# Will this change to a Trainium2 kernel pass its check?

The kernel runs 4 model parts in a row (eva02, gmlpl, whispd, pythia410) on the 8 cores of one Trainium2 chip. It is written with Tile and Bass and kept as a source tree under src/, which a build step joins into one file. The check builds it, runs it in the instruction-level simulator with the race detector on, and compares the outputs with a reference. The source before the change passes.

## The change

~~~diff
--- a/src/common/columns.py
+++ b/src/common/columns.py
@@ -29,6 +29,15 @@
         return t
     def turn(self, env, ident, s):
         return self.turn_dve(env, s, self.turn_pe(env, ident, s))
+    def piece(self, env, ident, s, bank):
+        ps = env.arena.bank16(bank, self.n)
+        t = s.pe(env.nc.tensor.transpose(ps, self.rows[:], ident[:self.n, :self.n]))
+        yield
+        wait(env.nc.scalar, t)
+        u = s.act(env.nc.scalar.copy(self.cols[:], ps))
+        s.keep(t, ident, self.rows)
+        s.keep(u, self.cols)
+        return u
     def block(self, name, n):
         return self.cols[:, self.first[name]:self.first[name] + n]
     def __call__(self, name, j=0, rows=None):
--- a/src/eva02/ffn.py
+++ b/src/eva02/ffn.py
@@ -2,7 +2,7 @@
 from concourse.mybir import ActivationFunctionType as Act
 from src.common import shared_stats
 from src.common.section import wait
-from src.common.warm import prime, warm
+from src.common.warm import BANK, prime
 from src.eva02 import config as c
 class Gate:
     def __init__(self, env, s, p, k, w, pair_of, free=None):
@@ -25,7 +25,7 @@
         first, *rest = self.pair_of
         self.part(first, kt)
         for i in rest:
-            for j in (kt,) if kt < c.KT - 2 else (c.KT - 2, c.KT - 1) if kt == c.KT - 1 else ():
+            for j in (kt,) if kt < c.KT - 4 else range(c.KT - 4, c.KT) if kt == c.KT - 1 else ():
                 self.part(i, j)
     def silu(self, i):
         nc, p, s = self.env.nc, self.p, self.s
@@ -58,7 +58,9 @@
     def finish(self, s):
         self.gate.s = s
         st = self.gate.multiply(self.i, None)
-        s.keep(shared_stats.turn_out(self.env, s, self.k, self.w.hst, self.w.st_rows, 6, st), self.env.arena.pairs[3])
+        t = s.used[BANK] = shared_stats.turn_out(self.env, s, self.k, self.w.hst, self.w.st_rows, BANK, st, s.used.get(BANK))
+        s.keep(t, *self.env.arena.homes([BANK]))
+        return st
 def normalize(env, s, w, mv_ready):
     wait(env.nc.vector, mv_ready)
     for i in range(w.n):
--- a/src/eva02/steps.py
+++ b/src/eva02/steps.py
@@ -107,9 +107,6 @@
     with Section(env, "eva_gate_last") as s:
         last.start(s)
         env.rank_on(env.nc.vector)
-def finish_last(env, last):
-    with Section(env, "eva_gate_out") as s:
-        last.finish(s)
 def gate_and_sums(env, k, p, pair):
     w = p.w["b"]
     with Section(env, "eva_gate_a") as s:
--- a/src/gmlpl/project.py
+++ b/src/gmlpl/project.py
@@ -3,18 +3,22 @@
 from src.gmlpl import config as c
 class GateHalf:
     def __init__(self, env, s, p, k, w):
-        self.env, self.s, self.p, self.w, self.done = env, s, p, w, [None, None]
-        for i in range(w.n):
-            env.nc.tensor.matmul(env.arena.bank(i, c.CH), lhsT=k.ones[:], rhs=p.bv[:], start=True, stop=False)
-        s.keep(s.now("pe"), k.ones)
+        self.env, self.s, self.p, self.k, self.w, self.done = env, s, p, k, w, [None, None]
+    def biases(self):
+        for i in range(self.w.n):
+            mm = self.env.nc.tensor.matmul(self.env.arena.bank(i, c.CH), lhsT=self.k.ones[:], rhs=self.p.bv[:], start=True, stop=False)
+        self.s.keep(self.s.pe(mm), self.k.ones)
+    def part(self, i, kt):
+        p, w = self.p, self.w
+        mm = self.env.nc.tensor.matmul(self.env.arena.bank(i, c.CH), lhsT=w.ht[:, kt, i * 128:(i + 1) * 128], rhs=p.win[:, kt, 1, :], start=False, stop=kt == c.KT - 1)
+        if kt == c.KT - 1:
+            self.done[i] = self.s.pe(mm)
+            self.s.keep(self.done[i], p.bv, w.ht, p.win)
     def block(self, kt, ready=None):
-        nc, p, w = self.env.nc, self.p, self.w
-        wait(nc.tensor, ready)
-        for i in range(w.n):
-            mm = nc.tensor.matmul(self.env.arena.bank(i, c.CH), lhsT=w.ht[:, kt, i * 128:(i + 1) * 128], rhs=p.win[:, kt, 1, :], start=False, stop=kt == c.KT - 1)
-            if kt == c.KT - 1:
-                self.done[i] = self.s.pe(mm)
-                self.s.keep(self.done[i], p.bv, w.ht, p.win)
+        wait(self.env.nc.tensor, ready)
+        self.part(0, kt)
+        for j in (kt,) if kt < c.KT - 3 else range(c.KT - 3, c.KT) if kt == c.KT - 1 else ():
+            self.part(1, j)
     def activate(self):
         nc, p, w, s = self.env.nc, self.p, self.w, self.s
         for i, tile in enumerate(w.tiles):
--- a/src/gmlpl/spatial.py
+++ b/src/gmlpl/spatial.py
@@ -12,12 +12,13 @@
             tr = nc.tensor.transpose(ps[:, (i - j) * 128:(i - j + 1) * 128], p.wpos[:, i, j * 128:(j + 1) * 128], k.ident[:])
         wait(nc.scalar, s.pe(tr))
         done.append(s.act(nc.scalar.copy(p.wt[:, j, j * 128:], ps)))
+        s.keep(done[-1], p.wt, *env.arena.homes([banks[j % len(banks)]]))
+    s.keep(s.now("pe"), p.wpos, k.ident)
+def mask_positions(env, s, p):
+    for j in range(c.TILES):
         diag = p.wt[:, j, j * 128:(j + 1) * 128]
-        wait(nc.gpsimd, done[-1])
-        t = s.pool(nc.gpsimd.affine_select(out=diag, in_=diag, pattern=[[1, 128]], compare_op=Alu.is_ge, fill=0.0, base=0, channel_multiplier=-1))
-    s.keep(s.now("pe"), p.wpos, k.ident)
+        t = s.pool(env.nc.gpsimd.affine_select(out=diag, in_=diag, pattern=[[1, 128]], compare_op=Alu.is_ge, fill=0.0, base=0, channel_multiplier=-1))
     s.keep(t, p.wt)
-    return done
 def norm_gate(env, s, p, w, ready):
     nc = env.nc
     wait(nc.vector, ready)
--- a/src/gmlpl/steps.py
+++ b/src/gmlpl/steps.py
@@ -5,30 +5,24 @@
 from src.common.warm import prime, warm
 from src.gmlpl import config as c
 from src.gmlpl import output, project, spatial
-def ahead(env, k, p):
-    pairs = env.arena.pairs
-    with Section(env, "gmlp_ahead") as s:
-        t = p.cols.turn(env, k.ident, s)
-        s.keep(t, pairs[3], p.cols.cols)
-        done = spatial.turn_positions(env, s, p, k, (2, 3))
-        s.keep(done[-2:], pairs[1])
-def project_in(env, k, p, wave, idle=0, main=True):
+def project_in(env, k, p, wave, beside):
     w, pairs = p.w[wave], env.arena.pairs
     with Section(env, f"gmlp_in_{wave}") as s:
-        warm(env, s, k, idle)
         prime(env, s, k, Act.Gelu_apprx_tanh)
         v = project.GateHalf(env, s, p, k, w)
-        env.fill.put(s, 1)
-        ready = turn_slots(env, s, k, w.rows, w.ht, (4, 5, 6), p.cols, "g_a", "b_a", (1, 3, 5), v.block)
+        used = []
+        def ahead():
+            v.biases()
+            used.append(beside(s))
+        ready = turn_slots(env, s, k, w.rows, w.ht, (4, 5, 6), p.cols, "g_a", "b_a", (1, 3, 5), v.block, extra=ahead)
         s.keep(ready, p.cols.cols)
-        s.keep(ready[-3:], pairs[2], pairs[3])
         st = v.activate()
+        spatial.turn_positions(env, s, p, k, (2, 3, 4, 5), [ready, used])
         t = shared_stats.turn_out(env, s, k, w.vst, w.st_rows, 6, st, ready)
         s.keep(t, pairs[3])
-        if main:
-            s.keep(project.main_half(env, s, p, w, (2, 3, 4), ready), pairs[1], pairs[2])
 def project_main(env, k, p, wave):
     with Section(env, f"gmlp_main_{wave}") as s:
+        spatial.mask_positions(env, s, p)
         s.keep(project.main_half(env, s, p, p.w[wave], (2, 3, 4)), *env.arena.pairs[1:3])
 def norm_gate(env, k, p, wave):
     w = p.w[wave]
--- a/src/schedule.py
+++ b/src/schedule.py
@@ -43,24 +43,21 @@
     wload.source(env, w, stream)
     eload.second(env, e, stream)
     eva.project(env, k, e, pipe)
-    Source(env, w, k, env.fill)
+    Source(env, w, k, env.fill, (e.cols2, w.cols, g.cols))
     eload.third(env, e, stream)
     wload.small(env, w, stream)
-    wload.attention_weights(env, w, stream)
     with meet(env, "a", ea.land[:]) as m:
         eva.attend(env, pipe, 4, turn_over=True)
         m.scatter(ea.part[:], a=16)
     gload.win(env, g, stream, after=ea.land)
     k.select(env)
-    eva.attend(env, pipe, 2)
-    eva.columns(env, k, e.cols2, w.cols)
     with meet(env, "a", *[r[:] for r in ea.rows]) as m:
-        eva.attend(env, pipe, 1)
+        eva.attend(env, pipe, 3)
         eva.own_rows(env, k, e, pipe)
         for part in ea.xn:
             m.gather(part[:], SPREAD, a=16)
     gload.rows(env, g, stream, after=ea.rows[-1])
-    gload.wout(env, g, stream)
+    wload.attention_weights(env, w, stream)
     with meet(env, "b", eb.land[:]) as m:
         eva.attend(env, pipe)
         m.scatter(eb.part[:], a=16)
@@ -75,22 +72,20 @@
     with meet(env, "a", ea.land[:]) as m:
         eva.down(env, k, e, "a")
         m.scatter(ea.part[:], a=16)
-    wload.ffn_weights(env, w, stream, after=ea.land)
     eva.gate_and_seeds(env, k, e, 1)
+    gload.wout(env, g, stream, after=eb.ht)
     with meet(env, "a", *[r[:] for r in ga.rows], env.y0[0:2]) as m:
         eva.finish(env, k, e, "a", 1, OwnNorm(env, ga))
         for part in ga.xn:
             m.gather(part[:], SPREAD, a=16)
         m.gather(ea.out[:], TO_DRAM, a=16)
-    last = LastSlot(env, e, k, eb, 0)
+    last = LastSlot(env, e, k, eb, 1)
     with meet(env, "b", eb.st_all[:]) as m:
         eva.gate(env, k, e, "b", [1], (0, 2))
         eva.gate_last(env, last)
-        gmlp.ahead(env, k, g)
-        eva.finish_last(env, last)
+        gmlp.project_in(env, k, g, "a", last.finish)
         m.gather(eb.st_rows[:], STATS)
     with meet(env, "a", ga.st_all[:]) as m:
-        gmlp.project_in(env, k, g, "a", main=False)
         m.gather(ga.st_rows[:], STATS)
     wenter.residual_rows(env, w)
     eva.store(env, ea)
@@ -113,7 +108,8 @@
         whisp.self_norm(env, k, w)
         m.scatter(eb.part[:, 0:2, :], a=16)
         whisp.self_attend(env, k, w)
-        pload.keys(env, q, stream, pcache.CHUNKS[:3], after=w.ht)
+        wload.ffn_weights(env, w, stream, after=w.ht)
+        pload.keys(env, q, stream, pcache.CHUNKS[:3])
         m.gather(w.mix[:], STATS)
     down.rest(env.fill)
     enter = Enter(env, g, k, gb)
--- a/src/whispd/source.py
+++ b/src/whispd/source.py
@@ -2,10 +2,12 @@
 from src.common.section import wait
 from src.whispd import config as c
 class Source:
-    def __init__(self, env, p, k, fill):
+    def __init__(self, env, p, k, fill, columns):
         self.env, self.nc, self.p, self.k = env, env.nc, p, k
         for kt in range(c.KT):
             fill.add(lambda s, bank, kt=kt: self.turn(s, bank, kt))
+        for cols in columns:
+            fill.add(lambda s, bank, cols=cols: cols.piece(env, k.ident, s, bank))
         for g, halves in ((0, (0,)), (0, (1,)), (1, (0, 1))):
             fill.add(lambda s, bank, g=g, halves=halves: self.keys(s, bank, g, halves), needs=halves == (0,))
         for i in range(c.ST):
~~~

## Review

The diff replaces gmlp.ahead and eva.finish_last in src/schedule.py with gmlp.project_in called with last.finish, and moves several weight loads. This look asks which loads and phases stand around these places, and in what order.

~~~text
$ cat -n src/schedule.py | sed -n '1,80p'
1	from concourse import mybir
2	from concourse.mybir import dt
3	from src.common.constants import Constants
4	from src.common.env import Env
5	from src.common.exchange import SPREAD, STATS, meet
6	from src.common.stream import Stream
7	from src.common.warm import Fill
8	from src.eva02 import config as ec
9	from src.eva02 import load as eload
10	from src.eva02 import steps as eva
11	from src.eva02.attention import Pipeline
12	from src.eva02.ffn import LastSlot, normalize
13	from src.eva02.pieces import Pieces as EvaPieces
14	from src.eva02.plan import Plan as EvaPlan
15	from src.gmlpl import config as gc
16	from src.gmlpl import load as gload
17	from src.gmlpl import steps as gmlp
18	from src.gmlpl.enter import OwnNorm
19	from src.gmlpl.output import own_rows
20	from src.gmlpl.pieces import Enter, Pieces as GmlpPieces
21	from src.gmlpl.plan import Plan as GmlpPlan
22	from src.pythia410 import cache as pcache
23	from src.pythia410 import config as pc
24	from src.pythia410 import load as pload
25	from src.pythia410 import steps as pythia
26	from src.pythia410.plan import Plan as PythiaPlan
27	from src.whispd import config as wc
28	from src.whispd import enter as wenter
29	from src.whispd import load as wload
30	from src.whispd import steps as whisp
31	from src.whispd.plan import Plan as WhispPlan
32	from src.whispd.source import Source
33	ZONES = (("const", 1792), ("front", 43520), ("main", 22528), ("wave_a", 33920), ("wave_b", 44288), ("side", 58496), ("link", 8192))
34	ORDERED = {mybir.EngineType.PE, mybir.EngineType.Activation, mybir.EngineType.DVE, mybir.EngineType.Pool}
35	TO_DRAM = "R (b a) d -> S b (R a) d"
36	def program(env, k, stream, e, g, w, q):
37	    ea, eb, ga, gb = e.w["a"], e.w["b"], g.w["a"], g.w["b"]
38	    pipe = Pipeline(env, e, k, 2)
39	    e.cols2.clear(env)
40	    w.cols.clear(env)
41	    eload.first(env, e, stream)
42	    wload.mask(env, w)
43	    wload.source(env, w, stream)
44	    eload.second(env, e, stream)
45	    eva.project(env, k, e, pipe)
46	    Source(env, w, k, env.fill)
47	    eload.third(env, e, stream)
48	    wload.small(env, w, stream)
49	    wload.attention_weights(env, w, stream)
50	    with meet(env, "a", ea.land[:]) as m:
51	        eva.attend(env, pipe, 4, turn_over=True)
52	        m.scatter(ea.part[:], a=16)
53	    gload.win(env, g, stream, after=ea.land)
54	    k.select(env)
55	    eva.attend(env, pipe, 2)
56	    eva.columns(env, k, e.cols2, w.cols)
57	    with meet(env, "a", *[r[:] for r in ea.rows]) as m:
58	        eva.attend(env, pipe, 1)
59	        eva.own_rows(env, k, e, pipe)
60	        for part in ea.xn:
61	            m.gather(part[:], SPREAD, a=16)
62	    gload.rows(env, g, stream, after=ea.rows[-1])
63	    gload.wout(env, g, stream)
64	    with meet(env, "b", eb.land[:]) as m:
65	        eva.attend(env, pipe)
66	        m.scatter(eb.part[:], a=16)
67	    with meet(env, "a", ea.st_all[:]) as m:
68	        eva.gate_and_sums(env, k, e, 2)
69	        m.gather(ea.st_rows[:], STATS)
70	    eva.low(env, e, "a")
71	    with meet(env, "b", eb.rows[0][:]) as m:
72	        eva.own_norm(env, k, e, "b", 2)
73	        m.gather(eb.xn[0][:], SPREAD, a=16)
74	    eva.pieces(env, 3, (7, 6, 0))
75	    with meet(env, "a", ea.land[:]) as m:
76	        eva.down(env, k, e, "a")
77	        m.scatter(ea.part[:], a=16)
78	    wload.ffn_weights(env, w, stream, after=ea.land)
79	    eva.gate_and_seeds(env, k, e, 1)
80	    with meet(env, "a", *[r[:] for r in ga.rows], env.y0[0:2]) as m:
~~~

Lines 49, 63 and 78 hold three loads that the change moves, and line 56 the columns step that becomes fill pieces. The callers of project_in stand further down. This look asks what runs after line 80, and who calls project_in and project_main there.

~~~text
$ cat -n src/schedule.py | sed -n '80,159p'
80	    with meet(env, "a", *[r[:] for r in ga.rows], env.y0[0:2]) as m:
81	        eva.finish(env, k, e, "a", 1, OwnNorm(env, ga))
82	        for part in ga.xn:
83	            m.gather(part[:], SPREAD, a=16)
84	        m.gather(ea.out[:], TO_DRAM, a=16)
85	    last = LastSlot(env, e, k, eb, 0)
86	    with meet(env, "b", eb.st_all[:]) as m:
87	        eva.gate(env, k, e, "b", [1], (0, 2))
88	        eva.gate_last(env, last)
89	        gmlp.ahead(env, k, g)
90	        eva.finish_last(env, last)
91	        m.gather(eb.st_rows[:], STATS)
92	    with meet(env, "a", ga.st_all[:]) as m:
93	        gmlp.project_in(env, k, g, "a", main=False)
94	        m.gather(ga.st_rows[:], STATS)
95	    wenter.residual_rows(env, w)
96	    eva.store(env, ea)
97	    wload.output_weights(env, w, stream, "o", after=ga.st_all)
98	    pload.down(env, q, stream, 0)
99	    gmlp.project_main(env, k, g, "a")
100	    eva.collect_hidden(env, k, e, "b")
101	    down = EvaPieces(env, e, k, eb)
102	    down.down(env.fill)
103	    with meet(env, "a", w.land[:, 0, :], ga.land[:], w.xb[:], env.y1[0:2], eb.land[:, 0:2, :], w.mg[:]) as m:
104	        gmlp.mix(env, k, g, lambda s: normalize(env, s, eb, None))
105	        m.scatter(g.part3[:], whisp.TO_OWNERS, a=wc.OWN)
106	        gmlp.partials(env, k, g)
107	        m.scatter(ga.part[:], a=16)
108	        whisp.enter_rows(env, k, w, g.bout, 1)
109	        m.gather(w.y1[:], whisp.TO_ALL)
110	        eva.pieces(env, 2, (7, 5))
111	        gmlp.finish(env, k, g, "a", ea.out, 1)
112	        m.gather(ga.out[:], TO_DRAM, a=16)
113	        whisp.self_norm(env, k, w)
114	        m.scatter(eb.part[:, 0:2, :], a=16)
115	        whisp.self_attend(env, k, w)
116	        pload.keys(env, q, stream, pcache.CHUNKS[:3], after=w.ht)
117	        m.gather(w.mix[:], STATS)
118	    down.rest(env.fill)
119	    enter = Enter(env, g, k, gb)
120	    with meet(env, "a", gb.rows[0][:], w.pays[:]) as m:
121	        norm = OwnNorm(env, gb)
122	        eva.finish(env, k, e, "b", 2, norm)
123	        whisp.cross_enter(env, k, w, lambda s: norm.apply(s, eb.out, None))
124	        m.gather(gb.xn[0][:], SPREAD, a=16)
125	        whisp.cross_attend(env, k, w)
126	        m.scatter(w.pay[:], "R (S a) n -> S a R n", a=wc.OWN)
127	    wload.output_weights(env, w, stream, "co", after=w.mixt)
128	    pload.keys(env, q, stream, pcache.CHUNKS[3:])
129	    pload.down(env, q, stream, 1)
130	    pload.attention_weights(env, q, stream, after=w.pays)
131	    with meet(env, "a", w.xn[:], gb.st_all[:]) as m:
132	        whisp.join(env, k, w, enter)
133	        m.gather(w.xn2[:], whisp.TO_ALL)
134	        m.gather(gb.st_rows[:], STATS)
135	    pload.up(env, q, stream)
136	    pload.values(env, q, stream, 1, after=w.xn)
137	    pload.bias_rows(env, q, stream)
138	    gmlp.store(env, ga)
139	    eva.columns(env, k, q.cols)
140	    pythia.turn_keys(env, k, q, pcache.CHUNKS[:3], warmers=3)
141	    with meet(env, "a", w.land[:, 0, :], eb.land[:, 2:3, :], w.y[:]) as m:
142	        whisp.feed_forward(env, k, w, lambda s: pcache.clear(env, s, q))
143	        m.scatter(w.pd[:], whisp.TO_OWNERS, a=wc.OWN)
144	        m.scatter(eb.part[:, 2:3, :], a=16)
145	        whisp.seed_finish(env, k, w)
146	        gmlp.norm_gate(env, k, g, "b")
147	        pythia.turn_keys(env, k, q, pcache.CHUNKS[3:], (4, 5), (0, 1, 2))
148	        whisp.finish(env, k, w)
149	        m.gather(w.y2own[:], whisp.TO_ALL)
150	    pload.values(env, q, stream, 0, after=w.y)
151	    with meet(env, "b", env.y0[2:5]) as m:
152	        eva.finish_rest(env, k, e, 1)
153	        m.gather(eb.out[:], TO_DRAM, a=16)
154	    pcache.tables(env, q)
155	    GmlpPieces(env, g, k, gb).output(env.fill)
156	    eva.pieces(env, 3)
157	    with meet(env, "a", gb.land[:], q.land[:, 0, :], env.y1[2:4], q.y[:]) as m:
158	        pythia.tokens(env, k, q, w.y)
159	        eva.pieces(env, len(env.fill.left))
~~~

Lines 93 to 99 show project_in and project_main called for wave a in schedule.py; for wave b, gb is handed to Enter at line 119 and to GmlpPieces at line 155. The change now queues the turning of e.cols2, w.cols and g.cols in env.fill. This look asks where these columns are loaded and turned, who uses fill.put, and where turn_slots and homes are defined.

~~~text
$ grep -rnE 'cols2|cols\.(rows|load|clear|turn|cols|put|add)|fill\.(put|add|left|take)|def (homes|bank16|bank|keep|now|turn_slots|turn_out|put)|eva\.pieces|\.cols = ' src
src/gmlpl/project.py:40:    s.keep(used[-1], w.u, p.cols.cols)
src/gmlpl/plan.py:27:        self.cols = Columns(env, a["link"], "g", 6, vec)
src/gmlpl/steps.py:11:        t = p.cols.turn(env, k.ident, s)
src/gmlpl/steps.py:12:        s.keep(t, pairs[3], p.cols.cols)
src/gmlpl/steps.py:21:        env.fill.put(s, 1)
src/gmlpl/steps.py:23:        s.keep(ready, p.cols.cols)
src/gmlpl/steps.py:47:        env.fill.put(s, 3, (7, 3, 2))
src/gmlpl/pieces.py:10:            env.fill.add(lambda s, bank, kt=kt: self.turn(s, bank, kt))
src/gmlpl/pieces.py:12:            env.fill.add(lambda s, bank, i=i: self.gate(s, bank, i), needs=i == 0)
src/gmlpl/pieces.py:14:            env.fill.add(lambda s, bank, m=m: self.main(s, bank, m))
src/gmlpl/pieces.py:27:        s.keep(u, w.ht, p.cols.cols)
src/gmlpl/pieces.py:53:        s.keep(u, w.u, p.cols.cols)
src/gmlpl/pieces.py:68:            fill.add(lambda s, bank, m=m: self.mix(s, bank, m))
src/gmlpl/pieces.py:71:                fill.add(lambda s, bank, i=i, h=h: self.partial(s, bank, i, h), needs=i + h == 0)
src/gmlpl/load.py:17:    stream.load([(p.wpos, p.wpos[:], s("gmlpl_w_pos0").rearrange("(i p) n -> p i n", p=128))], small, p.cols.loads(), after=after)
src/schedule.py:39:    e.cols2.clear(env)
src/schedule.py:40:    w.cols.clear(env)
src/schedule.py:56:    eva.columns(env, k, e.cols2, w.cols)
src/schedule.py:74:    eva.pieces(env, 3, (7, 6, 0))
src/schedule.py:110:        eva.pieces(env, 2, (7, 5))
src/schedule.py:156:    eva.pieces(env, 3)
src/schedule.py:159:        eva.pieces(env, len(env.fill.left))
src/common/warm.py:24:    def put(self, s, n=1, banks=(BANK,), hold=False):
src/common/section.py:11:    def now(self):
src/common/section.py:53:    def now(self, name):
src/common/section.py:55:    def keep(self, ticks, *tensors):
src/common/arena.py:35:    def homes(self, banks):
src/common/arena.py:37:    def bank(self, i, n=512, rows=128):
src/common/arena.py:39:    def bank16(self, i, n=1024, rows=128):
src/common/rows.py:4:def turn_slots(env, s, k, rows, dst, banks, cols, gain, bias, on_act, follow, lag=2, extra=None, free=None):
src/common/columns.py:11:        self.cols = zone.take(f"{prefix}_cols", [128, n], F32)
src/common/shared_stats.py:3:def turn_out(env, s, k, st, rows, bank, ready, free=None):
src/whispd/source.py:8:            fill.add(lambda s, bank, kt=kt: self.turn(s, bank, kt))
src/whispd/source.py:10:            fill.add(lambda s, bank, g=g, halves=halves: self.keys(s, bank, g, halves), needs=halves == (0,))
src/whispd/source.py:12:            fill.add(lambda s, bank, i=i: self.values(s, bank, i))
src/whispd/source.py:37:        s.keep(u, p.ckt[g], p.cols.cols)
src/whispd/plan.py:42:        self.cols = Columns(env, a["side"], "w", 7, vec)
src/whispd/steps.py:19:        env.fill.put(s, len(env.fill.left), (7, 5))
src/whispd/steps.py:42:        env.fill.put(s, 2, (7, 5))
src/whispd/steps.py:54:        env.fill.put(s, 2, (7, 6))
(81 lines in all)
~~~

The diff gives the finish of the last gate slot the bank BANK through s.used and arena.homes, both met in src/eva02/ffn.py. This look asks how the gate orders its blocks, and what start and finish wait on.

~~~text
$ cat -n src/eva02/ffn.py | sed -n '1,75p'
1	from concourse.mybir import AluOpType as Alu
2	from concourse.mybir import ActivationFunctionType as Act
3	from src.common import shared_stats
4	from src.common.section import wait
5	from src.common.warm import prime, warm
6	from src.eva02 import config as c
7	class Gate:
8	    def __init__(self, env, s, p, k, w, pair_of, free=None):
9	        self.env, self.s, self.p, self.k, self.w, self.pair_of, self.done = env, s, p, k, w, pair_of, {}
10	    def biases(self):
11	        for pair in self.pair_of.values():
12	            for g in range(2):
13	                mm = self.env.nc.tensor.matmul(self.env.arena.pair(pair, c.FF)[:, g, :], lhsT=self.k.ones[:], rhs=self.p.bgu[:, g, :], start=True, stop=False)
14	        self.s.keep(self.s.pe(mm), self.k.ones)
15	    def part(self, i, kt):
16	        nc, p, w = self.env.nc, self.p, self.w
17	        ps = self.env.arena.pair(self.pair_of[i], c.FF)
18	        for g in range(2):
19	            mm = nc.tensor.matmul(ps[:, g, :], lhsT=w.ht[:, kt, i * 128:(i + 1) * 128], rhs=p.wgu[:, kt, g, :], start=False, stop=kt == c.KT - 1)
20	        if kt == c.KT - 1:
21	            self.done[i] = self.s.pe(mm)
22	            self.s.keep(self.done[i], w.ht, p.wgu, p.bgu)
23	    def block(self, kt, ready=None):
24	        wait(self.env.nc.tensor, ready)
25	        first, *rest = self.pair_of
26	        self.part(first, kt)
27	        for i in rest:
28	            for j in (kt,) if kt < c.KT - 2 else (c.KT - 2, c.KT - 1) if kt == c.KT - 1 else ():
29	                self.part(i, j)
30	    def silu(self, i):
31	        nc, p, s = self.env.nc, self.p, self.s
32	        wait(nc.scalar, self.done.get(i))
33	        t = s.act(nc.scalar.activation(out=p.silu[i % 2][:], in_=self.env.arena.pair(self.pair_of[i], c.FF)[:, 0, :], func=Act.Silu))
34	        s.keep(t, p.silu[i % 2])
35	        return t
36	    def multiply(self, i, silu):
37	        nc, p, w, s = self.env.nc, self.p, self.w, self.s
38	        ps = self.env.arena.pair(self.pair_of[i], c.FF)
39	        wait(nc.vector, silu)
40	        hid = s.dve(nc.vector.tensor_tensor(out=w.hid[:, i, :], in0=ps[:, 1, :], in1=p.silu[i % 2][:], op=Alu.mult))
41	        wait(nc.vector, hid)
42	        st = s.dve(nc.vector.bn_stats(out=w.hst[:, i, :], in_=w.hid[:, i, :]))
43	        s.keep(hid, self.env.arena.pairs[self.pair_of[i]], p.silu[i % 2])
44	        s.keep(st, w.hid, w.hst)
45	        return st
46	    def activate(self, i):
47	        return self.multiply(i, self.silu(i))
48	class LastSlot:
49	    def __init__(self, env, p, k, w, pair):
50	        self.env, self.p, self.k, self.w, self.pair, self.i = env, p, k, w, pair, w.n - 1
51	    def start(self, s):
52	        self.gate = Gate(self.env, s, self.p, self.k, self.w, {self.i: self.pair})
53	        self.gate.biases()
54	        for kt in range(c.KT):
55	            self.gate.block(kt)
56	        prime(self.env, s, self.k, Act.Silu)
57	        s.keep([self.gate.done[self.i], self.gate.silu(self.i)], self.env.arena.pairs[self.pair])
58	    def finish(self, s):
59	        self.gate.s = s
60	        st = self.gate.multiply(self.i, None)
61	        s.keep(shared_stats.turn_out(self.env, s, self.k, self.w.hst, self.w.st_rows, 6, st), self.env.arena.pairs[3])
62	def normalize(env, s, w, mv_ready):
63	    wait(env.nc.vector, mv_ready)
64	    for i in range(w.n):
65	        t = s.dve(env.nc.vector.tensor_scalar(out=w.hid[:, i, :], in0=w.hid[:, i, :], scalar1=w.mv[:, i, 0:1], scalar2=w.mv[:, i, 1:2], op0=Alu.subtract, op1=Alu.mult))
66	    s.keep(t, w.mv, w.hid)
67	    return t
68	def norm_hidden(env, s, p, k, w, mv_ready, banks, free=None):
69	    nc, a = env.nc, env.arena
70	    t = normalize(env, s, w, mv_ready)
71	    wait(nc.tensor, t, free)
72	    ready = []
73	    for j in range(c.FFK):
74	        ps = a.bank16(banks[j], w.n * 128, c.FFW)
75	        for i in range(w.n):
~~~

ffn.py lines 51 to 61 show silu of the last slot in one section and its multiply in another, with None as wait, so the section decides that order. LastSlot moves from pair 0 to 1. This look asks what Section does on opening, closing, keep, now and used.

~~~text
$ cat -n src/common/section.py | sed -n '1,80p'
1	from collections import namedtuple
2	Tick = namedtuple("Tick", "line n")
3	class Line:
4	    def __init__(self, tc, name, step=1):
5	        self.sem, self.step, self.n = tc.alloc_semaphore(name), step, 0
6	    def mark(self, inst):
7	        inst.then_inc(self.sem, self.step)
8	        self.n += self.step
9	        return Tick(self, self.n)
10	    @property
11	    def now(self):
12	        return Tick(self, self.n)
13	def flat(ticks):
14	    for t in ticks:
15	        if isinstance(t, (list, tuple)) and not isinstance(t, Tick):
16	            yield from flat(t)
17	        elif t is not None:
18	            yield t
19	def wait(engine, *ticks):
20	    top = {}
21	    for t in flat(ticks):
22	        if t.n > top.get(t.line, 0):
23	            top[t.line] = t.n
24	    for line, n in top.items():
25	        engine.wait_ge(line.sem, n)
26	class Section:
27	    def __init__(self, env, name):
28	        self.env, self.name, self.done = env, name, {}
29	        self.lines, self.kept, self.used, self.primed = env.lines, {}, {}, None
30	    def __enter__(self):
31	        for line in self.lines.values():
32	            line.n = 0
33	        self.guard = self.env.tc.tile_critical(name=self.name, done=self.done)
34	        self.guard.__enter__()
35	        return self
36	    def __exit__(self, *error):
37	        if error[0] is None:
38	            self.env.fill.settle(self)
39	            for (_, line), (ap, n) in self.kept.items():
40	                self.done.setdefault((line.sem, n), []).append(ap)
41	            for line in self.lines.values():
42	                if line.n:
43	                    self.done.setdefault((line.sem, line.n), [])
44	        return self.guard.__exit__(*error)
45	    def pe(self, inst):
46	        return self.lines["pe"].mark(inst)
47	    def act(self, inst):
48	        return self.lines["act"].mark(inst)
49	    def dve(self, inst):
50	        return self.lines["dve"].mark(inst)
51	    def pool(self, inst):
52	        return self.lines["pool"].mark(inst)
53	    def now(self, name):
54	        return self.lines[name].now
55	    def keep(self, ticks, *tensors):
56	        for tick in flat([ticks]):
57	            for tensor in tensors:
58	                key = tensor.name, tick.line
59	                if tick.n > self.kept.get(key, (None, 0))[1]:
60	                    self.kept[key] = tensor[:], tick.n
~~~

The grep points to turn_slots at src/common/rows.py line 4, with an extra argument that now carries the gate biases and last.finish. This look asks where extra is called and which waits stand before and after it.

~~~text
$ cat -n src/common/rows.py | sed -n '1,50p'
1	from concourse.mybir import AluOpType as Alu
2	from concourse.mybir import ActivationFunctionType as Act
3	from src.common.section import wait
4	def turn_slots(env, s, k, rows, dst, banks, cols, gain, bias, on_act, follow, lag=2, extra=None, free=None):
5	    nc, n, kts, width = env.nc, rows[0].shape[1], dst.shape[1], rows[0].shape[2]
6	    ready = []
7	    for kt in range(kts):
8	        ps = env.arena.bank16(banks[kt % len(banks)], n * 128)
9	        wait(nc.tensor, free if kt < len(banks) else ready[kt - len(banks)])
10	        for b in range(n):
11	            part, at = divmod(kt * 128, width)
12	            tr = nc.tensor.transpose(ps[:, b * 128:(b + 1) * 128], rows[part][:, b, at:at + 128], k.ident[:])
13	        t = s.pe(tr)
14	        if kt == lag and extra:
15	            extra()
16	        if kt >= lag:
17	            follow(kt - lag, ready[kt - lag])
18	        g, o = cols(gain, kt), cols(bias, kt)
19	        if kt in on_act:
20	            wait(nc.scalar, t)
21	            ready.append(s.act(nc.scalar.activation(out=dst[:, kt, :], in_=ps, func=Act.Identity, scale=g, bias=o)))
22	        else:
23	            wait(nc.vector, t)
24	            ready.append(s.dve(nc.vector.tensor_scalar(out=dst[:, kt, :], in0=ps, scalar1=g, scalar2=o, op0=Alu.mult, op1=Alu.add)))
25	    s.keep(t, *rows, k.ident)
26	    for kt in range(kts - lag, kts):
27	        follow(kt, ready[kt])
28	    return ready
~~~

The grep points to Fill.put at src/common/warm.py line 24 and shows pieces queued by fill.add. The new cols pieces yield once and the last slot uses BANK. This look asks how put orders pieces, banks and s.used.

~~~text
$ cat -n src/common/warm.py | sed -n '1,70p'
1	from src.common.section import wait
2	BANK = 7
3	def warm(env, s, k, n):
4	    if not n:
5	        return None
6	    from_ident = k.ident[:].unsqueeze(1).to_broadcast([128, 4, 128])
7	    wait(env.nc.tensor, s.used.get(BANK))
8	    for _ in range(n):
9	        mm = env.nc.tensor.matmul(env.arena.bank(BANK), lhsT=k.ident[:], rhs=from_ident, start=True, stop=True)
10	    t = s.pe(mm)
11	    s.keep(t, k.ident, *env.arena.homes([BANK]))
12	    return t
13	def prime(env, s, k, func):
14	    wait(env.nc.scalar, s.primed)
15	    s.primed = s.act(env.nc.scalar.activation(out=k.prime[:], in_=k.ones[:, :1], func=func))
16	    s.keep(s.primed, k.prime, k.ones)
17	class Fill:
18	    def __init__(self, env):
19	        self.env, self.first, self.left, self.held = env, [], [], []
20	    def add(self, work, needs=False):
21	        self.left.append((work, needs))
22	    def urge(self, work):
23	        self.first.append((work, False))
24	    def put(self, s, n=1, banks=(BANK,), hold=False):
25	        found = bool(self.first or self.left)
26	        for i in range(min(n, len(self.first) + len(self.left))):
27	            bank = banks[i % len(banks)]
28	            work, needs = (self.first or self.left).pop(0)
29	            self.settle(s, None if needs else bank)
30	            wait(self.env.nc.tensor, *(s.used.values() if needs else [s.used.get(bank)]))
31	            body = work(s, bank)
32	            next(body)
33	            self.held.append((bank, body))
34	            if not hold:
35	                self.settle(s, bank)
36	        return found
37	    def settle(self, s, bank=None):
38	        for held in [h for h in self.held if bank in (None, h[0])]:
39	            self.held.remove(held)
40	            try:
41	                next(held[1])
42	            except StopIteration as stop:
43	                s.used[held[0]] = stop.value
44	                s.keep(stop.value, *self.env.arena.homes([held[0]]))
~~~

section.py shows per-section counts and kept tiles; rows.py lines 14 to 15 run extra at kt equal to lag, after that transpose; warm.py sets BANK to 7, and put takes up to n queued pieces, one by default. The grep named gmlpl/load.py line 17 for the rows of g.cols. This look asks which schedule call that load belongs to, since the piece must not run first.

~~~text
$ cat -n src/gmlpl/load.py | sed -n '1,40p'
1	from concourse import bass
2	from src.gmlpl import config as c
3	def by_k(ap):
4	    return ap.rearrange("(k p) n -> p k n", p=128)
5	def win(env, p, stream, after=None):
6	    s, me = env.src, env.rank_on(env.nc.sync)
7	    stream.load([(p.win, p.win[:, :, i, :], by_k(s("gmlpl_w_in0")[:, bass.ds(me * c.CH + i * c.INNER, c.CH)])) for i in (1, 0)], after=after)
8	def rows(env, p, stream, after=None):
9	    s, me = env.src, env.rank_on(env.nc.sync)
10	    small = [
11	        (p.bv, p.bv[:], env.ins["gmlpl_b_in0"][bass.ds(me * c.CH + c.INNER, c.CH)].unsqueeze(0)),
12	        (p.bpos, p.bpos[:], s("gmlpl_b_pos0").rearrange("a b -> b a")),
13	        (p.bout, p.bout[:], s("gmlpl_b_out0").unsqueeze(0)),
14	        (p.gs, p.gs[:], s("gmlpl_g_s0").partition_broadcast(128)),
15	        (p.bs, p.bs[:], s("gmlpl_b_s0").partition_broadcast(128)),
16	    ]
17	    stream.load([(p.wpos, p.wpos[:], s("gmlpl_w_pos0").rearrange("(i p) n -> p i n", p=128))], small, p.cols.loads(), after=after)
18	def wout(env, p, stream, after=None):
19	    stream.load([(p.wout, p.wout[:], env.src("gmlpl_w_out0").rearrange("(j p) n -> p j n", p=128))], after=after)
~~~

The three cols pieces stand in the queue after c.KT turn pieces of source.py, and schedule.py lines 51, 55, 58 and 65 call eva.attend. This look asks how many pieces each eva.attend takes, and what columns holds.

~~~text
$ cat -n src/eva02/steps.py | sed -n '1,80p'
1	from concourse.mybir import ActivationFunctionType as Act
2	from src.common import shared_stats
3	from src.common.rows import turn_slots
4	from src.common.section import Section, wait
5	from src.common.warm import prime, warm
6	from src.eva02 import config as c
7	from src.eva02 import ffn, front, own
8	def project(env, k, p, pipe):
9	    pairs, a = env.arena.pairs, env.arena
10	    w, wb = p.w["a"], p.w["b"]
11	    with Section(env, "eva_front") as s:
12	        warm(env, s, k, 12)
13	        tabs = front.Tables(env, s, p, k)
14	        normed = front.norm(env, s, p, {3: tabs.small})
15	        tabs.expand()
16	        ready = front.turn(env, s, p, k, normed, tabs)
17	        raw, qraw = front.keys_queries(env, s, p, w, ready)
18	        tabs.turn(ready)
19	        kr = front.Rotation(env, s, p, p.raw[:], p.kk[:], slice(0, c.TOKENS), a.pair(2, front.HALF), p.turnsin[0][:])
20	        qa = front.Rotation(env, s, p, w.raw[:], w.q[:], slice(0, 256), a.bank(3, 256), p.turnsin[1][:, :256])
21	        qb = front.Rotation(env, s, p, wb.raw[:], wb.q[:], slice(256, 640), a.bank(5, 384), p.turnsin[0][:, :384])
22	        qa.swap(qraw, ready)
23	        kr.swap(raw, ready)
24	        qbraw = front.queries(env, s, p, wb, 7, tabs.copied, None)
25	        kr.cosine(raw, tabs.done, on_pool=True)
26	        qa.cosine(qraw, tabs.done)
27	        qa.sine()
28	        kr.sine()
29	        qa.add()
30	        kr.add()
31	        pipe.use(s).begin([qa.done, kr.done], [raw, [qa.read, qraw]])
32	        qb.swap(qbraw, kr.read)
33	        vdone = front.values(env, s, p, [tabs.copied, qbraw], ready)
34	        qb.cosine(qbraw, tabs.done)
35	        qb.sine(kr.done)
36	        qb.add()
37	        s.keep(kr.done, p.raw, p.kk)
38	        s.keep(qa.done, w.raw, w.q)
39	        s.keep(qb.done, wb.raw, wb.q)
40	        s.keep(s.now("pe"), p.ht, p.wk, p.wq, p.wv, p.rot, k.ident)
41	        s.keep(vdone, p.v, pairs[3], pairs[4])
42	        s.keep(raw, pairs[0])
43	        s.keep([qa.read, qraw], pairs[1])
44	        s.keep([kr.read, qb.read], pairs[2])
45	        s.keep(qb.done, *p.turnsin, p.cos, p.sin, p.cols.cols)
46	        s.keep(vdone, p.cols.cols, p.bq8)
47	def columns(env, k, *sets, warmers=0):
48	    with Section(env, "columns") as s:
49	        for cols in sets:
50	            t = cols.turn(env, k.ident, s)
51	            s.keep(t, cols.cols, *env.arena.homes([cols.bank]))
52	        s.used[7] = t
53	        warm(env, s, k, warmers)
54	def pieces(env, n, banks=(7, 6)):
55	    if n:
56	        with Section(env, "pieces") as s:
57	            env.fill.put(s, n, banks)
58	def attend(env, pipe, rounds=None, turn_over=False):
59	    with Section(env, "eva_attend") as s:
60	        pipe.use(s)
61	        pipe.run(rounds) if rounds else pipe.finish()
62	        if turn_over:
63	            pipe.turn_over()
64	def own_rows(env, k, p, pipe):
65	    pair = pipe.take()[0]
66	    with Section(env, "eva_own_a") as s:
67	        own.seed_attention(env, s, p, k, p.w["a"], pair)
68	        ticks = own.sum_attention(env, s, k, p.w["a"], pair)
69	        own.norm_attention(env, s, k, p.w["a"], pair, ticks, pipe.use(s))
70	def own_norm(env, k, p, wave, pair):
71	    with Section(env, f"eva_own_{wave}") as s:
72	        own.norm_attention(env, s, k, p.w[wave], pair, [None, None])
73	def low(env, p, wave):
74	    with Section(env, f"eva_low_{wave}") as s:
75	        own.low(env, s, p.w[wave])
76	def gate_slots(env, s, k, p, w, slots, pair_of=(0, 1, 0), extra=None, beside=None):
77	    pairs = env.arena.pairs
78	    prime(env, s, k, Act.Silu)
79	    g = ffn.Gate(env, s, p, k, w, {i: pair_of[i] for i in slots})
80	    ready = None
~~~

load.py line 17 puts the rows of g.cols into gload.rows, after attend(4), attend(3) and own_rows; eva.attend leaves the counting to Pipeline. Hazards now: g.cols piece before its load, e.cols2 piece after its use, banks 2, 3 and 6, unread order of wt. Where are pieces taken, and what is c.KT?

~~~text
$ grep -rnE 'fill\.put\(|^ *(KT|TOKENS|WIDTH|TILES|D|ST|HEADS|SLOTS|INNER|CH|FF) *=|^(KT|TILES|D), |cols2|range\(rounds|def (run|finish|take|turn_over|begin|begin_pair|step|use)\(|\.homes\(|extra=|beside' src
src/gmlpl/config.py:2:D = 768
src/gmlpl/config.py:3:KT = D // 128
src/gmlpl/config.py:4:CH = 384
src/gmlpl/config.py:6:INNER = 3072
src/gmlpl/config.py:7:TILES = 4
src/gmlpl/config.py:8:TOKENS = 128 * TILES
src/gmlpl/steps.py:21:        env.fill.put(s, 1)
src/gmlpl/steps.py:47:        env.fill.put(s, 3, (7, 3, 2))
src/gmlpl/steps.py:60:def finish(env, k, p, wave, x, pair):
src/gmlpl/pieces.py:62:        s.keep(turn_out(self.env, s, self.k, self.w.vst, self.w.st_rows, bank, ready), *self.env.arena.homes([bank]))
src/schedule.py:39:    e.cols2.clear(env)
src/schedule.py:56:    eva.columns(env, k, e.cols2, w.cols)
src/schedule.py:170:def run(tc, ins, outs):
src/common/warm.py:11:    s.keep(t, k.ident, *env.arena.homes([BANK]))
src/common/warm.py:44:                s.keep(stop.value, *self.env.arena.homes([held[0]]))
src/common/arena.py:3:WIDTH = {BF16: 2, F32: 4, U8: 1}
src/common/arena.py:10:    def take(self, name, shape, dtype=BF16):
src/common/rows.py:4:def turn_slots(env, s, k, rows, dst, banks, cols, gain, bias, on_act, follow, lag=2, extra=None, free=None):
src/whispd/self_attention.py:70:    s.keep(u, *env.arena.homes([bank]))
src/whispd/config.py:3:D = 768
src/whispd/config.py:4:KT = D // 128
src/whispd/config.py:8:HEADS = 3
src/whispd/config.py:13:ST = SRC // 128
src/whispd/config.py:14:FF = 384
src/whispd/steps.py:19:        env.fill.put(s, len(env.fill.left), (7, 5))
src/whispd/steps.py:28:def cross_enter(env, k, p, beside):
src/whispd/steps.py:34:        beside(s)
src/whispd/steps.py:42:        env.fill.put(s, 2, (7, 5))
src/whispd/steps.py:54:        env.fill.put(s, 2, (7, 6))
src/whispd/steps.py:58:        def beside():
src/whispd/steps.py:60:            env.fill.put(s, 1)
src/whispd/steps.py:61:        u = cross_attention.weigh(env, s, p, 4, cross_attention.join(env, s, p, k, beside))
src/whispd/steps.py:65:        env.fill.put(s, len(env.fill.left), (6, 7))
src/whispd/steps.py:70:def feed_forward(env, k, p, beside):
src/whispd/steps.py:73:        beside(s)
src/whispd/steps.py:86:def finish(env, k, p):
src/whispd/block.py:22:        s.keep(u, *env.arena.homes([bank]), p.cols.cols)
src/whispd/block.py:54:            s.keep(t, *env.arena.homes([banks[g]]))
src/whispd/cross_attention.py:18:    env.fill.put(s, 1, hold=True)
src/whispd/cross_attention.py:47:def join(env, s, p, k, beside):
(104 lines in all)
~~~

The cut grep gave whispd config D of 768 and KT of 768 / 128 = 6, so e.cols2, w.cols and g.cols are pieces 7, 8 and 9; it did not show the takings of eva. schedule.py line 11 imports Pipeline from src/eva02/attention.py. This look asks whether its lines 1 to 80 take pieces.

~~~text
$ cat -n src/eva02/attention.py | sed -n '1,80p'
1	from concourse.mybir import AluOpType as Alu
2	from concourse.mybir import ActivationFunctionType as Act
3	from src.common.env import AX
4	from src.common.section import wait
5	from src.common.warm import warm
6	from src.eva02 import config as c
7	HALF = c.TOKENS // 2
8	class Pipeline:
9	    def __init__(self, env, p, k, warmers=0):
10	        self.env, self.nc, self.p, self.k = env, env.nc, p, k
11	        self.warmers = warmers
12	        self.units = [(p.w[w], i, h) for w, slots in c.WAVES.items() for i in range(len(slots)) for h in range(c.HEADS)]
13	        self.n = len(self.units)
14	        self.round, self.turn, self.pair_of, self.ahead = 0, 0, [], False
15	        self.rows, self.last = [], False
16	    def use(self, s):
17	        self.s = s
18	        self.scored, self.top, self.expd, self.normed, self.turned, self.copied, self.valued = ({} for _ in range(7))
19	        self.mixed, self.freed = {}, [None, None]
20	        return self
21	    def take(self):
22	        pair, self.turn = self.turn % 2, self.turn + 1
23	        return pair, self.freed[pair]
24	    def give(self, pair, tick):
25	        self.freed[pair] = tick
26	    def scores(self, u):
27	        w, slot, h = self.units[u]
28	        nc, p, rows = self.nc, self.p, slice(64 * h, 64 * h + 64)
29	        pair, free = self.take()
30	        self.pair_of.append(pair)
31	        ps = self.env.arena.pair(pair, HALF)
32	        wait(nc.tensor, free)
33	        for i in range(2):
34	            mm = nc.tensor.matmul(ps[:, i, :], lhsT=w.q[rows, slot * 128:(slot + 1) * 128], rhs=p.kk[rows, i * HALF:(i + 1) * HALF], start=True, stop=True)
35	        t = self.scored[u] = self.s.pe(mm)
36	        self.s.keep(t, w.q, p.kk, self.env.arena.pairs[pair])
37	    def maximum(self, u):
38	        nc, p, pair = self.nc, self.p, self.pair_of[u]
39	        wait(nc.vector, self.scored.get(u), self.expd.get(u - 2))
40	        t = self.top[u] = self.s.dve(nc.vector.tensor_reduce(out=p.neg[u % 2][:], in_=self.env.arena.pair(pair, HALF), axis=AX.XY, op=Alu.max, negate=True))
41	        self.s.keep(t, p.neg[u % 2], self.env.arena.pairs[pair])
42	    def exponential(self, u):
43	        nc, p, pair, i = self.nc, self.p, self.pair_of[u], u % 2
44	        wait(nc.scalar, self.top.get(u), self.turned.get(u - 2))
45	        t = self.expd[u] = self.s.act(nc.scalar.activation(out=p.p[i][:].rearrange("p (i n) -> p i n", i=2), in_=self.env.arena.pair(pair, HALF), func=Act.Exp, bias=p.neg[i][:], accum_out=p.sum[i][:]))
46	        self.give(pair, t)
47	        self.s.keep(t, p.neg[i], p.p[i], p.sum[i], self.env.arena.pairs[pair])
48	    def normalize(self, u):
49	        nc, p, i = self.nc, self.p, u % 2
50	        wait(nc.vector, self.expd.get(u))
51	        wait(nc.vector, self.s.dve(nc.vector.reciprocal(p.sum[i][:], p.sum[i][:])))
52	        t = self.normed[u] = self.s.dve(nc.vector.tensor_scalar(out=p.p[i][:], in0=p.p[i][:], scalar1=p.sum[i][:], scalar2=None, op0=Alu.mult))
53	        self.s.keep(t, p.p[i], p.sum[i])
54	    def transpose(self, u):
55	        nc, p = self.nc, self.p
56	        pt = self.env.arena.bank16(4 + u % 2, c.TOKENS)
57	        wait(nc.tensor, self.normed.get(u), self.copied.get(u - 2))
58	        for j in range(c.SLOTS):
59	            mm = nc.tensor.transpose(pt[:, j * 128:(j + 1) * 128], p.p[u % 2][:, j * 128:(j + 1) * 128], self.k.ident[:])
60	        t = self.turned[u] = self.s.pe(mm)
61	        self.s.keep(t, p.p[u % 2], self.k.ident, self.env.arena.pairs[2])
62	    def copy(self, u):
63	        nc, p, i = self.nc, self.p, u % 2
64	        pt = self.env.arena.bank16(4 + i, c.TOKENS)
65	        if u % 3 == 0 or self.env.fill.left:
66	            wait(nc.vector, self.turned.get(u), self.valued.get(u - 2))
67	            t = self.s.dve(nc.vector.tensor_copy(p.pt[i][:], pt))
68	        else:
69	            wait(nc.scalar, self.turned.get(u), self.valued.get(u - 2))
70	            t = self.s.act(nc.scalar.copy(p.pt[i][:], pt))
71	        self.copied[u] = t
72	        self.s.keep(t, p.pt[i], self.env.arena.pairs[2])
73	    def values(self, u):
74	        w, slot, h = self.units[u]
75	        nc, p, rows = self.nc, self.p, slice(64 * h, 64 * h + 64)
76	        mix = self.env.arena.bank(6, 128)
77	        wait(nc.tensor, self.copied.get(u), self.mixed.get(u // 2 - 1), self.s.used.get(6))
78	        for j in range(c.SLOTS):
79	            mm = nc.tensor.matmul(mix[rows, :], lhsT=p.v[:, j, rows], rhs=p.pt[u % 2][:, j * 128:(j + 1) * 128], start=j == 0, stop=j == c.SLOTS - 1)
80	        t = self.valued[u] = self.s.pe(mm)
~~~

Lines 1 to 80 showed no taking of pieces; copy at line 65 only chooses its engine by fill.left. Piece 9 must meet own_rows and gload.rows in the right order. This look asks what run, finish, turn_over and the rest of Pipeline take per round.

~~~text
$ cat -n src/eva02/attention.py | sed -n '81,150p'
81	        self.s.keep(t, p.v, p.pt[u % 2], self.env.arena.pairs[3])
82	        if h == 1:
83	            wait(nc.scalar, t)
84	            t = self.mixed[u // 2] = self.s.act(nc.scalar.activation(out=w.mixt[:, slot * 128:(slot + 1) * 128], in_=mix, func=Act.Identity, bias=p.cols("b_v")))
85	            self.s.keep(t, w.mixt, p.cols.cols, self.env.arena.pairs[3])
86	            for half in range(2):
87	                self.rows.append(lambda s, bank, half=half: self.out(s, bank, w, slot, half, u // 2))
88	            if w.name == "a" or self.last:
89	                self.urge_rows()
90	    def urge_rows(self):
91	        while self.rows:
92	            self.env.fill.urge(self.rows.pop(0))
93	    def out(self, s, bank, w, slot, half, i):
94	        nc, p, ps, cols = self.nc, self.p, self.env.arena.bank(bank), slice(half * 512, half * 512 + 512)
95	        wait(nc.tensor, self.mixed.get(i) if s is self.s else None)
96	        t = s.pe(nc.tensor.matmul(ps, lhsT=w.mixt[:, slot * 128:(slot + 1) * 128], rhs=p.wo[:, cols], start=True, stop=True))
97	        yield
98	        on_dve = bank % 2 == 0
99	        wait(nc.vector if on_dve else nc.scalar, t)
100	        u = s.dve(nc.vector.tensor_copy(w.part[:, slot, cols], ps)) if on_dve else s.act(nc.scalar.copy(w.part[:, slot, cols], ps))
101	        s.keep(t, w.mixt, p.wo)
102	        s.keep(u, w.part)
103	        return u
104	    def begin(self, ready, freed):
105	        self.freed = freed
106	        wait(self.nc.tensor, ready)
107	        for u in range(2):
108	            self.scores(u)
109	        for u in range(2):
110	            self.maximum(u)
111	            self.exponential(u)
112	        self.ahead = True
113	    def run(self, rounds):
114	        for _ in range(rounds):
115	            r = self.round
116	            if r + 1 < self.n and not self.ahead:
117	                self.maximum(r + 1)
118	                self.exponential(r + 1)
119	            self.round, self.ahead = r + 1, False
120	            if r + 2 < self.n:
121	                self.scores(r + 2)
122	            self.env.fill.put(self.s) or warm(self.env, self.s, self.k, self.warmers)
123	            if r < self.n:
124	                self.normalize(r)
125	                self.transpose(r)
126	            if 0 <= r - 1 < self.n:
127	                self.copy(r - 1)
128	                self.values(r - 1)
129	    def turn_over(self):
130	        r, self.round = self.round, self.round + 1
131	        self.env.fill.put(self.s)
132	        self.copy(r - 1)
133	        self.values(r - 1)
134	        self.maximum(r + 1)
135	        self.scores(r + 2)
136	        self.env.fill.put(self.s, 2, (7, 6))
137	        warm(self.env, self.s, self.k, 4)
138	        self.exponential(r + 1)
139	        self.normalize(r)
140	        self.transpose(r)
141	    def finish(self):
142	        self.last = True
143	        self.urge_rows()
144	        self.run(self.n + 1 - self.round)
145	        self.env.fill.put(self.s, len(self.env.fill.first), (7, 6, 1, 0))
~~~

Rounds take one piece each at attention.py line 122, but urged rows go first, so six c.KT turns are likely gone after attend(4), turn_over and attend(3). Nothing read shows how many pieces own_rows takes; that stays open. Does the check confirm that the changed order holds?

## Verdict

1. The change turns e.cols2, w.cols and g.cols as fill pieces, moves the finish of the last gate slot into project_in, uses pair 1 for it, moves loads and moves the mask.
2. Columns: before, eva.columns turned two sets at schedule.py line 56 and gmlp.ahead the third. Now they are pieces 7, 8 and 9 (KT = 768 / 128 = 6). The rows of g.cols are loaded by gload.rows, after own_rows, and piece 9 must follow. What own_rows takes was not read, nor the first use of e.cols2: open, the heaviest risk.
3. Banks 2 and 3: multiply and bn_stats (ffn.py lines 40 to 42) run in order and return st; turn_positions now receives [ready, used] with it. Its wait on that argument was not read: likely. The silu result comes from an earlier section: its tile is kept at ffn.py line 34, the pair at line 57.
4. PE order: rows.py lines 13 to 17 issue extra after the transpose of kt = 2 and before follow, so biases precede every block. Part 1 runs its last three blocks at the final one, after the wait on the last ready tick: sums stay whole.
5. Mask: Pool works in a later section on wt, whose ACT copies are now kept; likely ordered by Tile.
6. Loads: attention weights, wout and ffn weights come later; consumers and memory neighbours were not all read: open.
7. With these open, a pass weighs most.

Forecast: passes.

## The check

~~~text
tile_stack_eva02_gmlpl_whispd_pythia410.py: 50 modules, 2757 lines
Relative error of output 0 in the simulator: 5.331e-03
Relative error of output 1 in the simulator: 6.434e-03
Relative error of output 2 in the simulator: 7.832e-03
Relative error of output 3 in the simulator: 8.294e-03
1 passed
~~~

## What the pass rests on

The check passed with errors of 5.331e-03 to 8.294e-03, so the changed order held in that run; it does not show why, nor how many pieces own_rows takes. Does the pair given to LastSlot alone keep the gate biases of project_in away from the unread sums of the last slot?

LastSlot now uses pair 1. In project_in, extra issues v.biases, whose matmuls start banks 0 and 1 on the tensor engine, before last.finish issues the DVE multiply that reads the second half of the slot's pair. Both lie in one section, with no wait between that read and those matmuls in the lines read. With pair 0, as before the change, the biases should overwrite bank 1 while DVE still has to read it, so the race detector should report a data race.

~~~diff
--- a/src/schedule.py
+++ b/src/schedule.py
@@ -79,7 +79,7 @@
         for part in ga.xn:
             m.gather(part[:], SPREAD, a=16)
         m.gather(ea.out[:], TO_DRAM, a=16)
-    last = LastSlot(env, e, k, eb, 1)
+    last = LastSlot(env, e, k, eb, 0)
     with meet(env, "b", eb.st_all[:]) as m:
         eva.gate(env, k, e, "b", [1], (0, 2))
         eva.gate_last(env, last)
~~~

The check should fail: likely nothing orders the bias matmul of GateHalf.biases in src/gmlpl/project.py and the DVE multiply of src/eva02/ffn.py line 40 on bank 1.

~~~text
tile_stack_eva02_gmlpl_whispd_pythia410.py: 50 modules, 2757 lines
E   concourse.bass_interp.WorkerRaceCondition: Worker process crashed during simulation: 2 (exit code 1), 4 (exit code 1), 5 (exit code 1), 6 (exit code 1), 8 (exit code 1)
E   Worker 2 raised bass_rust.PsumBankConflict: PSUM bank conflict (core 1): PE WRITE(banks0) and the earlier DVE READ(banks0) both use PSUM bank 1, partitions 0-31, and nothing orders them: the earlier instruction is DVE instruction #136 and engine PE is only synchronized with DVE instructions through #133. Two engines may not access one 2048-byte PSUM bank within the same 32-partition quadrant at the same time, reads included and whether or not their bytes overlap (here partitions 0-127 on DVE and 0-127 on PE): the bank is one single-ported RAM per partition and the hardware does not arbitrate. On trn2 the NEFF runs to completion and NRT reports TRAINIUM_NC_ERROR_TYPE_PSUM_COLLISION (NRT_EXEC_COMPLETED_WITH_ERR, code 1004), a colliding read can return corrupted data and a colliding Activation or DVE write is mostly dropped; measured for every pairing of a PE write, an Activation read or write and a DVE read or write in one block, clean across quadrants and across banks. Order the two with a semaphore wait, or put them on different banks. (neuron-cc's scheduler fences such pairs, in
E   Prior Instruction I-1834 : DVE TensorTensor wait:S[line_pe]>=119 out=[dt.bfloat16@timed_kernel/e_hid_b_204_set+672:[[1008, 128], [1, 336]]] in=[dt.float32@banks0_set+512:[[1024, 128], [1, 336]], dt.bfloat16@timed_kernel/e_silu0_150_set:[[336, 128], [1, 336]]] op=AluOpType.mult  update:S[line_dve]++1 layer=timed_kernel
E   Current Instruction I-1833 :  PE Matmult out=[dt.float32@banks0_set+512:[[1024, 128], [1, 384]]] in=[dt.bfloat16@timed_kernel/g_bv_223_set:[[384, 1], [1, 384]], dt.bfloat16@timed_kernel/ones_row_99_set:[[128, 1], [1, 128]]] start_tensor_calc=True stop_tensor_calc=False tile_size=(32, 128) tile_position=(0, 0)  update:S[line_pe]++1 layer=timed_kernel
E   Prior READ AP: PhysicalAccessPattern(ap=[[1024, 128], [1, 336]], offset=512, dtype=dt.float32, dynamic_ap_info=None, memref='banks0', memsetref='banks0_set', shape_register=None, bass_ap=None)
E   Current WRITE AP: PhysicalAccessPattern(ap=[[1024, 128], [1, 384]], offset=512, dtype=dt.float32, dynamic_ap_info=None, memref='banks0', memsetref='banks0_set', shape_register=None, bass_ap=None)
E   Prior Instruction Traceback:
E     File "test_sim_stack_eva02_gmlpl_whispd_pythia410.py", line 1161, in test_tile_stack_eva02_gmlpl_whispd_pythia410
E       _rtest()
E     File "test_sim_stack_eva02_gmlpl_whispd_pythia410.py", line 867, in test_tile_stack_eva02_gmlpl_whispd_pythia410
E       _ret = tile_stack_eva02_gmlpl_whispd_pythia410_kernel(tc, ins, outs)
E     File "src/main.py:9, in tile_stack_eva02_gmlpl_whispd_pythia410_kernel
E       schedule__run(tc, ins, outs)
E     File "src/schedule.py:178, in schedule__run
E       schedule__program(env, k, stream, e, g, w, q)
E     File "src/schedule.py:86, in schedule__program
E       gmlpl_steps__project_in(env, k, g, "a", last.finish)
E     File "src/gmlpl/steps.py:17, in gmlpl_steps__project_in
E       ready = common_rows__turn_slots(env, s, k, w.rows, w.ht, (4, 5, 6), p.cols, "g_a", "b_a", (1, 3, 5), v.block, extra=ahead)
E     File "src/common/rows.py:15, in common_rows__turn_slots
E       extra()
E     File "src/gmlpl/steps.py:16, in ahead
E       used.append(beside(s))
E     File "src/eva02/ffn.py:60, in finish
E       st = self.gate.multiply(self.i, None)
E     File "src/eva02/ffn.py:40, in multiply
E       hid = s.dve(nc.vector.tensor_tensor(out=w.hid[:, i, :], in0=ps[:, 1, :], in1=p.silu[i % 2][:], op=eva02_ffn__Alu.mult))
E   Current Instruction Traceback:
E     File "test_sim_stack_eva02_gmlpl_whispd_pythia410.py", line 1161, in test_tile_stack_eva02_gmlpl_whispd_pythia410
E       _rtest()
E     File "test_sim_stack_eva02_gmlpl_whispd_pythia410.py", line 867, in test_tile_stack_eva02_gmlpl_whispd_pythia410
E       _ret = tile_stack_eva02_gmlpl_whispd_pythia410_kernel(tc, ins, outs)
E     File "src/main.py:9, in tile_stack_eva02_gmlpl_whispd_pythia410_kernel
E       schedule__run(tc, ins, outs)
E     File "src/schedule.py:178, in schedule__run
E       schedule__program(env, k, stream, e, g, w, q)
E     File "src/schedule.py:86, in schedule__program
E       gmlpl_steps__project_in(env, k, g, "a", last.finish)
E     File "src/gmlpl/steps.py:17, in gmlpl_steps__project_in
E       ready = common_rows__turn_slots(env, s, k, w.rows, w.ht, (4, 5, 6), p.cols, "g_a", "b_a", (1, 3, 5), v.block, extra=ahead)
...
E       v.biases()
E     File "src/gmlpl/project.py:9, in biases
E       mm = self.env.nc.tensor.matmul(self.env.arena.bank(i, gmlpl_config__CH), lhsT=self.k.ones[:], rhs=self.p.bv[:], start=True, stop=False)
E   (The other workers' errors are in this exception's `raised`, and on stderr.)
1 failed
~~~

## Why

In project_in, GateHalf.biases issues PE matmuls into banks 0 and 1, and last.finish then issues the DVE multiply of src/eva02/ffn.py line 40, in the same section. The changed src/schedule.py gives LastSlot pair 1, and the check passed. With pair 0 alone restored, worker 2 raised PsumBankConflict: nothing orders the bias matmul's write and the multiply's read of bank 1, and the DVE read was the earlier access. The runs do not isolate the column pieces, the moved loads or the mask.

The bias matmuls and the last slot's multiply held on one pair with finish_last in a section before project_in, held in one section on different pairs, and failed in one section on the same pair with no wait between them.

Read before the verdict: src/schedule.py:1-80, src/schedule.py:80-159, src/eva02/ffn.py:1-75, src/common/section.py:1-80, src/common/rows.py:1-50, src/common/warm.py:1-70, src/gmlpl/load.py:1-40, src/eva02/steps.py:1-80, src/eva02/attention.py:1-80, src/eva02/attention.py:81-150.
